# Will this change to a Trainium2 kernel pass its check?

The kernel runs 4 model parts in a row (lintf, samvit, mingru, tinystar) on the 8 cores of one Trainium2 chip. It is written with Tile and Bass and kept as a source tree under src/, which a build step joins into one file. The check builds it, runs it in the instruction-level simulator with the race detector on, and compares the outputs with a reference. The source before the change passes.

## The change

~~~diff
--- a/src/common/consts.py
+++ b/src/common/consts.py
@@ -1,5 +1,3 @@
-from src.common import mm
-from src.common.arena import bank
 from src.common.kit import BF, F32, OP, P
 PLAN = [
     ("const", "ident", [P, P], BF),
@@ -9,10 +7,6 @@
     ("const", "eps5", [P, 1], F32),
     ("const", "eps6", [P, 1], F32),
 ]
-def warm(k, s, n, b, after=(), cols=512):
-    row = k.t["ones"][:, 0:1].broadcast_to([P, cols])
-    mm.chain(s.pe, ((bank(k, b, [P, cols]), k.t["ones"][:], row) for _ in range(n)), after=after)
-    s.holds(k.t["ones"], k.banks[b])
 def make(k, s):
     ident, swap, ones, ones_bd = (k.t[n] for n in ("ident", "swap", "ones", "ones_bd"))
     a = s.pool.memset(ident[:], 0.0)
--- a/src/common/exchange.py
+++ b/src/common/exchange.py
@@ -8,8 +8,7 @@
     "kv": ("sam_k", "sam_v"),
     "hidden_in": ("sam_hh",),
     "sums": ("sam_recv",),
-    "x": ("min_x",),
-    "roots": ("min_r",),
+    "x": ("min_xr",),
     "z": ("min_z",),
     "step": ("tin_hh",),
     "step_sums": ("tin_parts",),
--- a/src/common/kit.py
+++ b/src/common/kit.py
@@ -1,6 +1,7 @@
 from concourse import mybir
 BF = mybir.dt.bfloat16
 F32 = mybir.dt.float32
+WORDS = mybir.dt.int32
 ACT = mybir.ActivationFunctionType
 OP = mybir.AluOpType
 X = mybir.AxisListType.X
--- a/src/common/mm.py
+++ b/src/common/mm.py
@@ -6,6 +6,13 @@
             pe.wait(*marks[0])
         inst = pe.engine.matmul(out, lhsT, rhs, start=i == 0, stop=i == len(mms) - 1)
     return pe.count(inst, last)
+def idle(k, s, n, b, after=()):
+    s.pe.wait(*after)
+    ones, out = k.t["ones"], k.banks[b]
+    for i in range(n):
+        inst = s.pe.engine.matmul(out[:, :], ones[:], ones[:, 0:1].broadcast_to([128, 512]), start=True, stop=True)
+    if n:
+        s.pe.count(inst)
 def transposes(pe, pairs, ident, after=(), last=()):
     pe.wait(*after)
     for out, in_ in pairs:
--- a/src/common/norm.py
+++ b/src/common/norm.py
@@ -14,7 +14,7 @@
         return s.act.activation(out, in_, ACT.Identity, bias=0.0 if b is None else b, scale=g, after=after)
     lane = s.dve if who == "dve" else s.pool
     return lane.tensor_scalar(out, in_, g, b, OP.mult, *([] if b is None else [OP.add]), after=after)
-def feature_norm(k, s, tag, x, xb, h, kts, width, eps, gain, shift, banks, after, share=("dve", "act", "pool")):
+def feature_norm(k, s, tag, x, xb, h, kts, width, eps, gain, shift, banks, after, share=("dve", "act", "pool"), idle=(0, 0, 0)):
     _, nd, n = x.shape
     sq, t, rstd = k.t[f"{tag}_sq"], k.t[f"{tag}_t"], k.t[f"{tag}_rstd"]
     src, m = x, after[0]
@@ -23,9 +23,11 @@
         m = mm.chain(s.pe, ((tot, k.t["ones"][:], xb[:, kt, :]) for kt in kts), after=[after[1]])
         src = k.t[f"{tag}_c"][:]
         m = s.dve.scalar_tensor_tensor(src, spread(tot, nd, n), -1.0 / width, x, OP.mult, OP.add, after=[m, after[0]], last=[k.banks[banks[0]]])
+        mm.idle(k, s, idle[0], banks[1])
     m = s.act.activation(sq[:], src, ACT.Square, after=[m])
     var = bank(k, banks[1], [P, n])
     m = mm.chain(s.pe, ((var, k.t["ones"][:], sq[:, kt, :]) for kt in kts), after=[m], last=[sq])
+    mm.idle(k, s, idle[1], idle[2])
     m = inverse_root(k, s, rstd[:], var, 1.0 / width, eps, [m], last=[k.banks[banks[1]]])
     m = s.dve.tensor_tensor(t[:], src, spread(rstd[:], nd, n), OP.mult, after=[m])
     return [
--- a/src/lintf/mix.py
+++ b/src/lintf/mix.py
@@ -7,20 +7,21 @@
     parts, sbd = k.t["lin_parts"], k.t["lin_sbd"]
     tot = bank(k, plan.TOTAL, [P, KT, 65])
     m = mm.chain(s.pe, ((tot.rearrange("p a b -> p (a b)"), k.t["ident"][:], parts[:, r, :]) for r in range(8)))
-    ksum = s.dve.tensor_copy(k.t["lin_ksum"][:], tot[:, :, 64:65], after=[m], last=[k.t["lin_ksum"]])
-    s.act.copy(sbd[0:64, :, 0:64], tot[0:64, :, 0:64], after=[ksum])
-    s.dve.tensor_copy(sbd[64:128, :, 64:128], tot[64:128, :, 0:64])
-    s.holds(parts, sbd, k.t["ident"], k.banks[plan.TOTAL])
-    return m
-def mixed(k, s, half):
+    ksum = s.dve.tensor_copy(k.t["lin_ksum"][:], tot[:, :, 64:65], after=[m])
+    top = s.act.copy(sbd[0:64, :, 0:64], tot[0:64, :, 0:64], after=[ksum])
+    low = s.dve.tensor_copy(sbd[64:128, :, 64:128], tot[64:128, :, 0:64])
+    s.holds(parts, sbd, k.t["lin_ksum"], k.t["ident"], k.banks[plan.TOTAL])
+    return ksum, top, low
+def mixed(k, s, half, state=(None, None, None)):
     b = plan.REST[half]
     q, qk, r, mix = k.t["lin_q"], k.t["lin_qk"], k.t["lin_r"], k.t["lin_mix"]
     cols = slice(half * N, half * N + N)
-    m = s.dve.tensor_tensor(qk[:], q[:, :, cols], k.t["lin_ksum"][:].broadcast_to([P, KT, N]), OP.mult)
+    m = s.dve.tensor_tensor(qk[:], q[:, :, cols], k.t["lin_ksum"][:].broadcast_to([P, KT, N]), OP.mult, after=[state[0]])
     den, num = bank(k, b["den"], [P, KT * N]), bank(k, b["num"], [P, KT, N])
     m = mm.chain(s.pe, [(den, k.t["ones_bd"][:], qk[:].rearrange("p a b -> p (a b)"))], after=[m])
-    n = mm.chain(s.pe, ((num[:, i, :], k.t["lin_sbd"][:, i, :], q[:, i, cols]) for i in range(KT)))
+    n = mm.chain(s.pe, ((num[:, i, :], k.t["lin_sbd"][:, i, :], q[:, i, cols]) for i in range(KT)), after=state[1:])
     flat = r[:].rearrange("p a b -> p (a b)")
+    mm.idle(k, s, 3 * half, b["out"])
     m = norm.reciprocal(k, s, flat, den, DEN_EPS, [m], last=[k.banks[b["den"]]])
     m = s.dve.tensor_tensor(mix[:], num, r[:], OP.mult, after=[m, n], last=[k.banks[b["num"]]])
     s.holds(q, qk, r, k.t["lin_sbd"], k.t["lin_ksum"], k.t["ones_bd"], k.t[DEN_EPS])
--- a/src/lintf/norm_in.py
+++ b/src/lintf/norm_in.py
@@ -15,6 +15,7 @@
         at = slice(g * 256, g * 256 + 256)
         a = s.dve.tensor_scalar(xn[:, at], x[:, at], mv[:, 0:1], rs[:], OP.subtract, OP.mult, after=[m])
         tp = bank(k, plan.TP[g], [P, 2, P], BF)
+        mm.idle(k, s, 2, plan.TP[g], [m])
         b = mm.transposes(s.pe, ((tp[:, i, :], xn[:, (2 * g + i) * P : (2 * g + i + 1) * P]) for i in range(2)), k.t["ident"][:], after=[a])
         for i in range(2):
             j = 2 * g + i
--- a/src/lintf/query.py
+++ b/src/lintf/query.py
@@ -12,5 +12,6 @@
     m = mm.chain(s.pe, mms)
     flat = "p a b -> p (a b)"
     elu1(k, s, q[:].rearrange(flat), out.rearrange(flat), k.t["lin_min"][:], [m])
+    mm.idle(k, s, 6, plan.REST[1]["num"])
     s.holds(h, q, k.t["lin_min"], k.t["vec_lintf"], k.t["ident"], k.slot_of["lin_wq"], k.banks[plan.Q])
 
--- a/src/lintf/second.py
+++ b/src/lintf/second.py
@@ -8,8 +8,9 @@
     residual = lambda m: (x[:, m * P : (m + 1) * P], k.t["ident"][:, half * N : half * N + N])
     w = mm.column_blocks([k.w["lin_wo"]], KT)
     out, m = project.project(k, s, b["out"], w, lambda kt: mix[:, kt, :], KT, KT, N, "lintf_b_o", residual, ready=lambda kt: [mixed])
+    mm.idle(k, s, half, b["norm"][0])
     xb, xf = project.split_sum(k, s, "lin", out, b["out"], [m])
-    ready = norm.feature_norm(k, s, "lin", x2[:], x2b[:], k.t["lin_hn"], range(KT), WIDTH, EPS, "lintf_g_m", "lintf_b_m", b["norm"], (xf, xb))
+    ready = norm.feature_norm(k, s, "lin", x2[:], x2b[:], k.t["lin_hn"], range(KT), WIDTH, EPS, "lintf_g_m", "lintf_b_m", b["norm"], (xf, xb), idle=(3 * half, 4 * half, b["up"][0]))
     s.holds(x, mix, x2, x2b, *(k.t["lin_" + n] for n in ("sq", "c", "t", "rstd", "hn")), k.t["ident"], k.t["ones"], k.t[EPS], k.t["vec_lintf"], k.t["cols_lintf"], k.slot_of["lin_wo"])
     return xf, ready
 def mlp(k, s, half, xf, ready):
--- a/src/lintf/state.py
+++ b/src/lintf/state.py
@@ -20,6 +20,7 @@
     mv = mm.chain(s.pe, mms)
     mk = elu1(k, s, kk[:], kp, tmp[:], [mk])
     mv = s.act.copy(v[:, :, 0:P], vp.rearrange("p (c n) -> p c n", n=P), after=[mv])
+    marks = []
     for g in range(2):
         sp = bank(k, plan.STATE[g], [P, 2, 129])
         at = slice(2 * g, 2 * g + 2)
@@ -27,6 +28,7 @@
         copy = (s.dve.tensor_copy, s.act.copy)[g]
         copy(part[0:64, at, 0:64], sp[0:64, :, 0:64], after=[m])
         copy(part[64:128, at, 0:64], sp[64:128, :, 64:128])
-        copy(part[:, at, 64:65], sp[:, :, 128:129])
+        marks.append(copy(part[:, at, 64:65], sp[:, :, 128:129]))
     s.holds(k.t["lin_h"], kk, v, part, tmp, k.t["vec_first"], k.t["ident"], k.slot_of["lin_wk"], *(k.banks[b] for b in (plan.K, plan.V, *plan.STATE)))
+    return marks
 
--- a/src/mingru/gates.py
+++ b/src/mingru/gates.py
@@ -1,10 +1,10 @@
 from src.common import mm, vectors
 from src.common.arena import bank
-from src.common.kit import ACT, OP, P
+from src.common.kit import ACT, F32, OP, P
 from src.mingru import plan
 from src.mingru.config import FIRST, FROM, KT, LAST, T
 def project(k, s):
-    x, w = k.t["min_x"], k.w["min_w3"]
+    x, w = k.t["min_xr"], k.w["min_w3"]
     marks = []
     for b, i in ((plan.F, 2), (plan.U, 1), (plan.Y, 0)):
         out = bank(k, b, [P, T])
@@ -14,13 +14,14 @@
 def run(k, s):
     f, u, sd, keep, shut, trail, zs = (k.t["min_" + n] for n in ("f", "u", "s", "keep", "shut", "trail", "zs"))
     mf, mu, my = project(k, s)
-    r = k.t["min_r"][:, 0:FROM, :].rearrange("p r c -> p (r c)")
+    r = k.t["min_xr"][:, 0:FROM, 256:384].bitcast(F32)
+    by_core = lambda t: t.rearrange("p (r c) -> p r c", r=FROM)
     full = lambda b: bank(k, b, [P, T])
-    m = s.dve.tensor_tensor(f[:], full(plan.F), r, OP.mult, after=[mf], last=[k.banks[plan.F]])
+    m = s.dve.tensor_tensor(by_core(f[:]), by_core(full(plan.F)), r, OP.mult, after=[mf], last=[k.banks[plan.F]])
     m = s.act.activation(f[:], f[:], ACT.Tanh, bias=k.t["min_halfb"][:], scale=0.5, after=[m])
     ms = s.pool.tensor_scalar(shut[:], f[:], -0.5, 0.5, OP.mult, OP.add, after=[m])
-    mu = s.dve.tensor_tensor(u[:], full(plan.U), r, OP.mult, after=[mu], last=[k.banks[plan.U]])
-    my = s.dve.tensor_tensor(sd[:], full(plan.Y), r, OP.mult, after=[my], last=[k.banks[plan.Y]])
+    mu = s.dve.tensor_tensor(by_core(u[:]), by_core(full(plan.U)), r, OP.mult, after=[mu], last=[k.banks[plan.U]])
+    my = s.dve.tensor_tensor(by_core(sd[:]), by_core(full(plan.Y)), r, OP.mult, after=[my], last=[k.banks[plan.Y]])
     mk = s.dve.tensor_scalar(keep[:], f[:], 0.5, 0.5, OP.mult, OP.add, after=[m])
     my = s.act.activation(sd[:], sd[:], ACT.Silu, after=[my])
     mu = s.dve.scalar_tensor_tensor(u[:], u[:], vectors.column(k, "mingru_b_u"), shut[:], OP.add, OP.mult, after=[mu, ms])
@@ -28,7 +29,7 @@
     s.dve.wait(m, my)
     for lo, n, a in ((0, FIRST, 0), (8 * FIRST, LAST, FIRST)):
         cut = lambda t: t[:, lo : lo + 8 * n].rearrange("p (s c) -> p s c", s=8)
-        s.dve.tensor_tensor(zs[:, :, a : a + n], cut(trail), cut(sd), OP.mult)
-    s.holds(f, u, sd, keep, shut, trail, zs, k.t["min_r"], k.t["min_halfb"], k.t["cols_mingru"])
-    return mf
+        m = s.dve.tensor_tensor(zs[:, :, a : a + n], cut(trail), cut(sd), OP.mult)
+    s.holds(f, u, sd, keep, shut, trail, zs, k.t["min_halfb"], k.t["cols_mingru"])
+    return m
 
--- a/src/mingru/own.py
+++ b/src/mingru/own.py
@@ -1,8 +1,8 @@
 from concourse.bass import ds
 from src.mingru.config import FIRST, FROM, KT, LAST, N, T
 def run(k, s):
-    x, xt, own = k.t["min_x"], k.t["min_xt"], k.t["min_own"]
-    m = s.pool.tensor_copy(xt[:].rearrange("p k (r c) -> p r k c", r=FROM), x[:, 0:FROM, :].rearrange("p r (k c) -> p r k c", k=KT))
+    x, xt, own = k.t["min_xr"], k.t["min_xt"], k.t["min_own"]
+    m = s.pool.tensor_copy(xt[:].rearrange("p k (r c) -> p r k c", r=FROM), x[:, 0:FROM, 0:256].rearrange("p r (k c) -> p r k c", k=KT))
     s.pool.tensor_copy(own[:, :, 0:FIRST], xt[:, :, ds(k.pid * FIRST, FIRST)], after=[m])
     s.pool.tensor_copy(own[:, :, FIRST:N], xt[:, :, ds(k.pid * LAST + (T - 8 * LAST), LAST)])
     s.holds(x, xt, own)
--- a/src/mingru/plan.py
+++ b/src/mingru/plan.py
@@ -1,10 +1,9 @@
 from src.common.kit import BF, F32, P
 TENSORS = [
-    ("recv", "min_x", [P, 8, 256], BF),
-    ("recv", "min_r", [P, 8, 64], F32),
+    ("recv", "min_xr", [P, 8, 384], BF),
+    ("odd", "min_send", [P, 384], BF, "sam_p"),
     ("recv", "min_z", [P, 8, 40], BF),
     ("odd", "min_ssq", [P, 4, 64], BF),
-    ("odd", "min_srs", [P, 64], F32),
     ("even", "min_xt", [P, 4, 320], BF),
     ("even", "min_own", [P, 4, 40], BF),
     ("const", "min_halfb", [P, 1], F32),
--- a/src/mingru/stats.py
+++ b/src/mingru/stats.py
@@ -1,6 +1,6 @@
 from src.common import mm, norm, vectors
 from src.common.arena import bank
-from src.common.kit import ACT, OP, P
+from src.common.kit import ACT, F32, OP, P
 from src.mingru import plan
 from src.mingru.config import EPS, KT, WIDTH
 def fold_gain(k, s):
@@ -9,11 +9,15 @@
         s.dve.tensor_scalar(w[:, kt], w[:, kt], vectors.column(k, "mingru_g_a", kt), None, OP.mult)
     s.dve.tensor_scalar(k.t["min_halfb"][:], vectors.column(k, "mingru_b_f"), 1.5, 0.5, OP.add, OP.mult)
     s.holds(k.slot_of["min_w3"], k.t["min_halfb"], k.t["cols_mingru"])
-def roots(k, s):
-    y, sq, rs = k.t["sam_y"], k.t["min_ssq"], k.t["min_srs"]
-    m = s.act.activation(sq[:], y[:, 0:KT, :], ACT.Square)
+def sent(k):
+    send = k.t["min_send"]
+    return send[:, 0:256].rearrange("p (a b) -> p a b", a=KT), send[:, 256:384].bitcast(F32)
+def roots(k, s, m):
+    (x, rs), sq = sent(k), k.t["min_ssq"]
+    m = s.act.activation(sq[:], x, ACT.Square, after=[m])
     var = bank(k, plan.STATS, [P, 64])
     m = mm.chain(s.pe, ((var, k.t["ones"][:], sq[:, kt, :]) for kt in range(KT)), after=[m])
-    norm.inverse_root(k, s, rs[:], var, 1.0 / WIDTH, EPS, [m], last=[k.banks[plan.STATS]])
-    s.holds(y, sq, rs, k.t["ones"], k.t[EPS])
+    m = norm.inverse_root(k, s, rs, var, 1.0 / WIDTH, EPS, [m], last=[k.banks[plan.STATS]])
+    s.holds(sq, k.t["min_send"], k.t["ones"], k.t[EPS])
+    return m
 
--- a/src/samvit/project_in.py
+++ b/src/samvit/project_in.py
@@ -5,18 +5,20 @@
 from src.samvit.config import EPS, FOLD, KT, N, SCALE, WIDTH
 def keys_values(k, s):
     y, h = k.t["lin_y1"], k.t["sam_h"]
-    ready = norm.feature_norm(k, s, "sam_a", y[:], y[:], h, FOLD, WIDTH, EPS, "samvit_g_a", "samvit_b_a", plan.NORM_A, (None, None))
+    ready = norm.feature_norm(k, s, "sam_a", y[:], y[:], h, FOLD, WIDTH, EPS, "samvit_g_a", "samvit_b_a", plan.NORM_A, (None, None), idle=(3, 4, plan.K))
     k_all, v_all, wv = k.t["sam_k"], k.t["sam_v"], k.w["sam_wv"]
     out, m = project.project(k, s, plan.K, mm.column_blocks([k.w["sam_wk"]], KT), lambda kt: h[:, kt, :], KT, KT, N, "samvit_b_k", ready=lambda kt: [ready[kt]])
     s.act.copy(k_all[:, 0], out, after=[m], last=[k.banks[plan.K]])
+    marks = []
     for g in range(2):
         b, at = plan.V[g], slice(g * 384, g * 384 + 384)
         out = bank(k, b, [N, 384])
         mms = [vectors.bias_row_mm(k, out[:, c * P : (c + 1) * P], "samvit_b_v", 3 * g + c, N) for c in range(3)]
         m = mm.chain(s.pe, mms + [(out, h[:, kt, :], wv[:, kt, at]) for kt in range(KT)])
-        (s.dve.tensor_copy, s.act.copy)[g](v_all[0:N, at], out, after=[m])
+        marks.append((s.dve.tensor_copy, s.act.copy)[g](v_all[0:N, at], out, after=[m]))
     s.holds(y, h, k_all, v_all, *(k.t["sam_a_" + n] for n in ("sq", "c", "t", "rstd")), *(k.banks[b] for b in plan.V))
     s.holds(*(k.t[n] for n in ("ident", "ones", EPS, "vec_samvit", "cols_samvit")), k.slot_of["sam_wk"], k.slot_of["sam_wv"])
+    return marks
 def queries(k, s):
     h, q = k.t["sam_h"], k.t["sam_q"]
     out, m = project.project(k, s, plan.Q, mm.column_blocks([k.w["sam_wq"]], KT), lambda kt: h[:, kt, :], KT, KT, N, "samvit_b_q")
--- a/src/samvit/second.py
+++ b/src/samvit/second.py
@@ -9,9 +9,10 @@
     w = mm.column_blocks([k.w["sam_wo"]], KT)
     out, m = project.project(k, s, plan.OUT, w, lambda kt: mix[:, kt, :], KT, KT, N, "samvit_b_o", residual, ready=lambda kt: [mixed])
     xb, xf = project.split_sum(k, s, "sam", out, plan.OUT, [m])
-    norm.feature_norm(k, s, "sam", x2[:], x2b[:], hh[:, 0], range(KT), WIDTH, EPS, "samvit_g_m", "samvit_b_m", plan.NORM_M, (xf, xb))
+    ready = norm.feature_norm(k, s, "sam", x2[:], x2b[:], hh[:, 0], range(KT), WIDTH, EPS, "samvit_g_m", "samvit_b_m", plan.NORM_M, (xf, xb), idle=(3, 4, plan.UP[0]))
     s.holds(y, mix, x2, x2b, hh, *(k.t["sam_" + n] for n in ("sq", "c", "t", "rstd")), k.slot_of["sam_wo"])
     s.holds(*(k.t[n] for n in ("ident", "ones", EPS, "vec_samvit", "cols_samvit")))
+    return ready
 def mlp(k, s):
     hh, hid, x2, own, send = (k.t["sam_" + n] for n in ("hh", "hid", "x2", "own", "send"))
     up = mm.column_blocks([k.w["sam_up0"], k.w["sam_up1"]], 6)
@@ -21,12 +22,14 @@
     per = KT // len(outs)
     for g, (out, m) in enumerate(zip(outs, ms)):
         at, b = slice(g * per, g * per + per), [k.banks[plan.DOWN[g]]]
-        m = s.act.copy(send[:, at, :], out[:, :, N : 2 * N], after=[m], last=[send] if g else ())
-        s.dve.tensor_tensor(own[:, at, :], out[:, :, 0:N], x2[:, at, :], OP.add, after=[m], last=b)
+        sent = s.act.copy(send[:, at, :], out[:, :, N : 2 * N], after=[m], last=[send] if g else ())
+        s.dve.tensor_tensor(own[:, at, :], out[:, :, 0:N], x2[:, at, :], OP.add, after=[sent], last=b)
     s.holds(hh, hid, x2, own, k.t["ident"], k.t["vec_samvit"], *(k.slot_of[n] for n in ("sam_up0", "sam_up1", "sam_down0", "sam_down1")))
-def finish(k, s):
-    y = k.t["sam_y"]
-    m = s.dve.tensor_tensor(y[:], k.t["sam_own"][:], k.t["sam_recv"][:], OP.add)
-    s.holds(y, k.t["sam_own"], k.t["sam_recv"])
+    return sent
+def finish(k, s, first, tiles):
+    y, own, recv = k.t["sam_y"], k.t["sam_own"], k.t["sam_recv"]
+    m = s.dve.tensor_tensor(first, own[:, 0:tiles, :], recv[:, 0:tiles, :], OP.add)
+    s.dve.tensor_tensor(y[:], own[:], recv[:], OP.add)
+    s.holds(y, own, recv)
     return m
 
--- a/src/schedule.py
+++ b/src/schedule.py
@@ -1,7 +1,7 @@
 from contextlib import ExitStack
 from src import outputs, setup
 from src.common import arena, consts, exchange, rows, tables, vectors
-from src.common.kit import Kit
+from src.common.kit import WORDS, Kit
 from src.common.section import section
 from src.common.stream import Stream
 from src.lintf import loads as lin_loads
@@ -50,24 +50,20 @@
         tinystar(k, take)
 def lintf(k, take):
     with section(k, "lin_in") as s:
-        stats = norm_in.stats(k, s)
+        m = norm_in.stats(k, s)
         vectors.columns(k, s, "first", 7)
-        state.run(k, s, norm_in.run(k, s, stats))
+        s.sp.wait(*state.run(k, s, norm_in.run(k, s, m)))
+    take(7)
+    vectors.load(k, "mingru", k.sp)
+    vectors.load(k, "tinystar", k.sp)
     exchange.all_gather(k, "state", k.t["lin_parts"][:], k.t["lin_part"][:].rearrange("p a b -> p (a b)"), "R p c -> S p R c")
     with section(k, "lin_q") as s:
         query.run(k, s)
-        consts.warm(k, s, 8, 1)
     for name, b in (("lintf", 2), ("samvit", 3)):
         with section(k, f"cols_{name}") as s:
             vectors.columns(k, s, name, b)
-    with section(k, "lin_state") as s:
-        s.sp.wait(mix.state(k, s))
-    take(11)
-    vectors.load(k, "mingru", k.sp)
-    vectors.load(k, "tinystar", k.sp)
-    take(1)
     with section(k, "lin_attend1") as s:
-        xf, ready = lin_second.attend(k, s, 1, mix.mixed(k, s, 1))
+        xf, ready = lin_second.attend(k, s, 1, mix.mixed(k, s, 1, mix.state(k, s)))
         tables.use(k, "gelu")
         lin_second.mlp(k, s, 1, xf, ready)
     tables.use(k, "ln_exp")
@@ -81,7 +77,8 @@
         s.holds(k.t["lin_rows0"], k.t["ident"])
 def samvit(k, take):
     with section(k, "sam_kv") as s:
-        project_in.keys_values(k, s)
+        s.sp.wait(*project_in.keys_values(k, s))
+    take(4)
     exchange.pair_swap(k, "kv", [(k.t["sam_k"][:, 1], k.t["sam_k"][:, 0]), (k.t["sam_v"][64:128, :], k.t["sam_v"][0:64, :])])
     with section(k, "sam_q") as s:
         project_in.queries(k, s)
@@ -90,28 +87,29 @@
     outputs.send(k, "y0", 1)
     lintf_first_half(k, 0)
     with section(k, "sam_attention") as s:
-        sam_second.attend(k, s, sam_attention.run(k, s))
+        s.sp.wait(*sam_second.attend(k, s, sam_attention.run(k, s)))
+    take(4)
     tables.use(k, "gelu")
     exchange.pair_swap(k, "hidden_in", [(k.t["sam_hh"][:, 1], k.t["sam_hh"][:, 0])])
     lintf_first_half(k, 1)
     outputs.send(k, "y0", 0)
     with section(k, "sam_mlp") as s:
-        sam_second.mlp(k, s)
+        s.sp.wait(sam_second.mlp(k, s))
+    take(1)
     exchange.pair_swap(k, "sums", [(k.t["sam_recv"][:], k.t["sam_send"][:])])
     tables.use(k, "ln_exp")
     with section(k, "min_cols") as s:
         vectors.columns(k, s, "mingru", 0)
     with section(k, "min_gain") as s:
         stats.fold_gain(k, s)
-    with section(k, "sam_finish") as s:
-        sam_second.finish(k, s)
 def mingru(k, take):
     flat = "p a b -> p (a b)"
-    exchange.all_gather(k, "x", k.t["min_x"][:], k.t["sam_y"][:, 0:4, :].rearrange(flat), "R p c -> S p R c")
-    with section(k, "min_roots") as s:
-        stats.roots(k, s)
+    with section(k, "sam_finish") as s:
+        x, _ = stats.sent(k)
+        s.sp.wait(stats.roots(k, s, sam_second.finish(k, s, x, 4)))
+    take(2)
     tables.use(k, "silu")
-    exchange.all_gather(k, "roots", k.t["min_r"][:], k.t["min_srs"][:], "R p c -> S p R c")
+    exchange.all_gather(k, "x", k.t["min_xr"][:].bitcast(WORDS), k.t["min_send"][:].bitcast(WORDS), "R p c -> S p R c")
     with section(k, "sam_rows") as s:
         rows.to_rows(k, s, k.t["sam_y"], k.t["sam_rows"][:], sam_plan.ROWS)
         s.holds(k.t["sam_y"], k.t["sam_rows"], k.t["ident"])
@@ -120,7 +118,7 @@
     outputs.send(k, "y1")
     with section(k, "min_gates") as s:
         s.sp.wait(gates.run(k, s))
-    take(7)
+    take(6)
     outputs.store(k, "y0")
     tables.use(k, "ln_exp")
     exchange.all_to_all(k, "z", k.t["min_z"][:], k.t["min_zs"][:].rearrange(flat), "R p (S c) -> S p R c")
@@ -128,11 +126,10 @@
         own.run(k, s)
     with section(k, "tin_turn") as s:
         tin_keys.turn(k, s, range(6))
+    outputs.store(k, "y1")
     with section(k, "min_second") as s:
         marks = min_second.attend(k, s)
         min_second.mlp(k, s, *marks)
-    take(5)
-    outputs.store(k, "y1")
     tables.use(k, "ln_exp")
 def tinystar(k, take):
     flat = "p a b -> p (a b)"
--- a/src/setup.py
+++ b/src/setup.py
@@ -1,5 +1,5 @@
 from concourse.bass import ds
-from src.common import consts, tables, vectors
+from src.common import consts, mm, tables, vectors
 from src.common.section import section
 from src.samvit import bias as sam_bias
 from src.tinystar import keys as tin_keys
@@ -13,7 +13,8 @@
     tables.use(k, "ln_exp")
     vectors.load(k, "lintf", k.act)
     with section(k, "consts") as s:
-        consts.warm(k, s, 20, 0, [consts.make(k, s)])
+        mm.idle(k, s, 18, 0, [consts.make(k, s)])
+        s.holds(k.banks[0])
     k.dve.memset(k.t["lin_v"][:, :, 128:129], 1.0)
     k.dve.memset(k.t["lin_sbd"][:], 0.0)
     return pid
~~~

## Review

The change merges two gathers into one and moves take calls in src/schedule.py. The question is how src/schedule.py, before the change, sets up the loads and orders the lintf sections and take calls that the change moves.

~~~text
$ cat -n src/schedule.py | sed -n '1,80p'
1	from contextlib import ExitStack
2	from src import outputs, setup
3	from src.common import arena, consts, exchange, rows, tables, vectors
4	from src.common.kit import Kit
5	from src.common.section import section
6	from src.common.stream import Stream
7	from src.lintf import loads as lin_loads
8	from src.lintf import mix, norm_in, query, state
9	from src.lintf import plan as lin_plan
10	from src.lintf import second as lin_second
11	from src.mingru import gates, own, stats
12	from src.mingru import loads as min_loads
13	from src.mingru import plan as min_plan
14	from src.mingru import second as min_second
15	from src.samvit import attention as sam_attention
16	from src.samvit import bias as sam_bias
17	from src.samvit import loads as sam_loads
18	from src.samvit import plan as sam_plan
19	from src.samvit import project_in
20	from src.samvit import second as sam_second
21	from src.tinystar import attention as tin_attention
22	from src.tinystar import keys as tin_keys
23	from src.tinystar import loads as tin_loads
24	from src.tinystar import plan as tin_plan
25	from src.tinystar import queries
26	from src.tinystar import second as tin_second
27	SLOTS = 16
28	PLANS = (consts.PLAN, vectors.PLAN, lin_plan.TENSORS, sam_plan.TENSORS, min_plan.TENSORS, tin_plan.TENSORS)
29	def run(tc, ins, outs):
30	    with ExitStack() as es:
31	        k = Kit(tc, ins, outs)
32	        es.enter_context(arena.placed(k, PLANS, SLOTS))
33	        k.gathers = outputs.gathers(k)
34	        es.enter_context(exchange.opened(k, k.gathers))
35	        es.enter_context(tc.manual_schedule())
36	        stream = Stream(k)
37	        loads = [*lin_loads.loads(ins), *sam_loads.loads(ins), *min_loads.loads(ins), *tin_loads.loads(ins)]
38	        loads.insert(16, tin_loads.past(ins, "k"))
39	        loads.insert(22, tin_loads.past(ins, "v"))
40	        loads = iter(loads)
41	        take = lambda n: stream.run(next(loads) for _ in range(n))
42	        pid = setup.first(k)
43	        take(3)
44	        sam_bias.load(k, k.sp, pid)
45	        vectors.load(k, "samvit", k.sp)
46	        setup.zeros(k)
47	        lintf(k, take)
48	        samvit(k, take)
49	        mingru(k, take)
50	        tinystar(k, take)
51	def lintf(k, take):
52	    with section(k, "lin_in") as s:
53	        stats = norm_in.stats(k, s)
54	        vectors.columns(k, s, "first", 7)
55	        state.run(k, s, norm_in.run(k, s, stats))
56	    exchange.all_gather(k, "state", k.t["lin_parts"][:], k.t["lin_part"][:].rearrange("p a b -> p (a b)"), "R p c -> S p R c")
57	    with section(k, "lin_q") as s:
58	        query.run(k, s)
59	        consts.warm(k, s, 8, 1)
60	    for name, b in (("lintf", 2), ("samvit", 3)):
61	        with section(k, f"cols_{name}") as s:
62	            vectors.columns(k, s, name, b)
63	    with section(k, "lin_state") as s:
64	        s.sp.wait(mix.state(k, s))
65	    take(11)
66	    vectors.load(k, "mingru", k.sp)
67	    vectors.load(k, "tinystar", k.sp)
68	    take(1)
69	    with section(k, "lin_attend1") as s:
70	        xf, ready = lin_second.attend(k, s, 1, mix.mixed(k, s, 1))
71	        tables.use(k, "gelu")
72	        lin_second.mlp(k, s, 1, xf, ready)
73	    tables.use(k, "ln_exp")
74	def lintf_first_half(k, part, marks=None):
75	    if part == 0:
76	        with section(k, "lin_attend0") as s:
77	            return lin_second.attend(k, s, 0, mix.mixed(k, s, 0))
78	    with section(k, "lin_mlp0") as s:
79	        m = lin_second.mlp(k, s, 0, None, [None] * 4)
80	        rows.to_rows(k, s, k.t["lin_y0"], k.t["lin_rows0"][:], lin_plan.REST[0]["rows"], [m])
~~~

Old take counts are 3 (line 43), 11 (65), 1 (68), 7 and 5, sum 27; the new ones are 3, 7, 4, 4, 1, 2 and 6, also 27. The question is how src/common/stream.py issues a load, and on which waits.

~~~text
$ cat -n src/common/stream.py | sed -n '1,37p'
1	from math import prod
2	from src.common.arena import SLOT
3	from src.common.kit import P
4	PATTERNS = {1: ("p (a) -> p a",), 2: ("p (a b) -> p a b",), 3: ("p (a b c) -> p a b c",)}
5	def whole(src, *shape):
6	    return [(lambda v: v, src)], shape
7	def cols(w, lo=0, hi=None):
8	    hi = w.shape[1] if hi is None else hi
9	    return whole(w[:, lo:hi].rearrange("(k p) n -> p k n", p=P), w.shape[0] // P, hi - lo)
10	def rows(w, lo, hi):
11	    return whole(w[lo * P : hi * P, :].rearrange("(k p) n -> p k n", p=P), hi - lo, w.shape[1])
12	def side_by_side(*ws):
13	    kk, n = ws[0].shape
14	    pieces = [(lambda v, i=i: v[:, :, i, :], w[:, :].rearrange("(k p) n -> p k n", p=P)) for i, w in enumerate(ws)]
15	    return pieces, (kk // P, len(ws), n)
16	class Stream:
17	    def __init__(self, k):
18	        self.k, self.next = k, 0
19	        self.sems = [k.tc.alloc_semaphore(f"slot{i}") for i in range(len(k.slots))]
20	    def load(self, group):
21	        k, i = self.k, self.next % len(self.k.slots)
22	        slot, at, n, done = k.slots[i], 0, 0, {}
23	        with k.tc.tile_critical(name=f"load{self.next}", done=done):
24	            for name, (pieces, shape) in group:
25	                size = prod(shape)
26	                view = slot[:, at : at + size].rearrange(*PATTERNS[len(shape)], **dict(zip("abc", shape)))
27	                for select, src in pieces:
28	                    k.sp.dma_start(out=select(view), in_=src).then_inc(self.sems[i], 16)
29	                    n += 16
30	                k.w[name], k.slot_of[name] = view, slot
31	                at += size
32	            assert at <= SLOT, group
33	            done[(self.sems[i], n)] = [slot[:]]
34	        self.next += 1
35	    def run(self, groups):
36	        for group in groups:
37	            self.load(group)
~~~

In src/schedule.py the change moves the take calls before exchanges. The question is what holds registers in a section of src/common/section.py and what its per-engine lanes count.

~~~text
$ cat -n src/common/section.py | sed -n '1,41p'
1	from contextlib import contextmanager
2	NAMES = ("pe", "act", "dve", "pool")
3	class Lane:
4	    def __init__(self, name, engine, sem, done):
5	        self.engine, self.sem, self.done, self.n, self.passed = engine, sem, done, 0, {}
6	        self.serial = name == "pool"
7	    def wait(self, *marks):
8	        for lane, n in filter(None, marks):
9	            if self.passed.get(id(lane), 0) < n:
10	                self.engine.wait_ge(lane.sem, n)
11	                self.passed[id(lane)] = n
12	    def count(self, inst, last=()):
13	        inst.then_inc(self.sem, 1)
14	        self.n += 1
15	        if last:
16	            self.done.setdefault((self.sem, self.n), []).extend(t[:] for t in last)
17	        return self, self.n
18	    def __getattr__(self, name):
19	        call = getattr(self.engine, name)
20	        def counted(*args, after=(), last=(), **kw):
21	            self.wait(*after, (self, self.n) if self.serial else None)
22	            return self.count(call(*args, **kw), last)
23	        return counted
24	class Section:
25	    def __init__(self, k):
26	        self.done, self.held = {}, []
27	        self.lanes = [Lane(n, getattr(k, n), k.sems[n], self.done) for n in NAMES]
28	        self.pe, self.act, self.dve, self.pool = self.lanes
29	        self.sp = Lane("sp", k.sp, None, self.done)
30	    def holds(self, *tensors):
31	        self.held += [t[:] for t in tensors]
32	    def close(self):
33	        for lane in self.lanes:
34	            if lane.n:
35	                self.done.setdefault((lane.sem, lane.n), []).extend(self.held)
36	@contextmanager
37	def section(k, name):
38	    s = Section(k)
39	    with k.tc.tile_critical(name=name, done=s.done):
40	        yield s
41	        s.close()
~~~

The schedule lines showed placement through arena.placed with 16 slots at line 32. The question is how src/common/arena.py places const, recv, odd and even tiles and what the optional fifth plan field, sam_p in the changed plan, means.

~~~text
$ cat -n src/common/arena.py | sed -n '1,51p'
1	from contextlib import contextmanager
2	from src.common.kit import BF, F32, P
3	PRIVATE = ("const", "recv", "keys")
4	SHARED = ("even", "odd")
5	SLOT = 4608
6	def size_of(shape, dtype):
7	    n = 4 if dtype == F32 else 2
8	    for s in shape[1:]:
9	        n *= s
10	    return (n + 31) // 32 * 32
11	def layout(plans, slots):
12	    end = {r: 0 for r in PRIVATE + SHARED}
13	    spots = {}
14	    for plan in plans:
15	        at = {r: end[r] if r in PRIVATE else 0 for r in end}
16	        for region, name, shape, dtype, *over in plan:
17	            assert name not in spots, name
18	            if over:
19	                spots[name] = spots[over[0]]
20	                continue
21	            spots[name] = (region, at[region])
22	            at[region] += size_of(shape, dtype)
23	        for r in end:
24	            end[r] = max(end[r], at[r])
25	    base, total = {}, slots * SLOT * 2
26	    for r in PRIVATE + SHARED:
27	        base[r], total = total, total + end[r]
28	    return {name: base[region] + at for name, (region, at) in spots.items()}, total
29	@contextmanager
30	def placed(k, plans, slots):
31	    nc = k.nc
32	    spots, total = layout(plans, slots)
33	    with nc.sbuf_tensor("arena", [P, total // 2], BF) as arena:
34	        base = nc.lookup_mloc(arena).addr
35	        for plan in plans:
36	            for _, name, shape, dtype, *_ in plan:
37	                k.t[name] = nc.alloc_sbuf_tensor_at(name, list(shape), dtype, offset=base + spots[name])
38	        k.slots = [nc.alloc_sbuf_tensor_at(f"slot{i}", [P, SLOT], BF, offset=base + i * SLOT * 2) for i in range(slots)]
39	        k.banks = [nc.alloc_psum_tensor(f"bank{i}", [P, 512], F32) for i in range(8)]
40	        yield
41	def bank(k, i, shape, dtype=F32, base=0):
42	    n = 1
43	    for s in shape[1:]:
44	        n *= s
45	    ap = k.banks[i][:, :]
46	    if dtype == BF:
47	        ap = ap.bitcast(BF)
48	    ap = ap[base : base + shape[0], 0:n]
49	    if len(shape) == 3:
50	        ap = ap.rearrange("p (a b) -> p a b", a=shape[1])
51	    return ap
~~~

arena.py gives a tile with a fifth field the address of that named tile without reserving bytes (lines 18 to 20), so min_send lies on sam_p. The question is which samvit tiles lie at and beside sam_p in src/samvit/plan.py, with shapes and regions.

~~~text
$ cat -n src/samvit/plan.py | sed -n '1,35p'
1	from src.common.kit import BF, F32, P
2	TENSORS = [
3	    ("const", "sam_rev", [P, P], BF),
4	    ("odd", "sam_pb", [P, 6, 2, 64], BF),
5	    ("odd", "sam_h", [P, 6, 64], BF),
6	    ("recv", "sam_k", [P, 2, 6, 64], BF),
7	    ("recv", "sam_v", [P, 768], BF),
8	    ("odd", "sam_q", [P, 6, P], BF),
9	    ("odd", "sam_mx", [P, 6], F32),
10	    ("odd", "sam_p", [P, 6, P], BF),
11	    ("odd", "sam_pt", [P, 6, P], BF),
12	    ("odd", "sam_hid", [P, 12, P], BF, "sam_p"),
13	    ("odd", "sam_rinv", [P, 6, 64], F32),
14	    ("odd", "sam_t", [P, 6, 64], F32, "sam_rinv"),
15	    ("odd", "sam_mix", [P, 6, 64], BF),
16	    ("odd", "sam_send", [P, 6, 64], BF, "sam_mix"),
17	    ("odd", "sam_x2", [P, 6, 64], F32),
18	    ("odd", "sam_a_c", [P, 4, 64], F32, "sam_x2"),
19	    ("odd", "sam_x2b", [P, 6, 64], BF),
20	    ("odd", "sam_a_sq", [P, 4, 64], BF, "sam_x2b"),
21	    ("odd", "sam_sq", [P, 6, 64], BF),
22	    ("odd", "sam_c", [P, 6, 64], F32),
23	    ("odd", "sam_a_t", [P, 4, 64], F32, "sam_c"),
24	    ("odd", "sam_own", [P, 6, 64], F32, "sam_c"),
25	    ("odd", "sam_rstd", [P, 64], F32),
26	    ("odd", "sam_a_rstd", [P, 64], F32, "sam_rstd"),
27	    ("recv", "sam_hh", [P, 2, 6, 64], BF),
28	    ("recv", "sam_recv", [P, 6, 64], BF),
29	    ("odd", "sam_y", [P, 6, 64], BF),
30	    ("odd", "sam_rows", [64, 768], BF, "sam_q"),
31	]
32	NORM_A, K, V, Q = (4, 5), 6, (7, 4), 5
33	S, PT, DEN, MIX = (6, 7), (4, 5), 0, 1
34	OUT, NORM_M = 2, (3, 0)
35	UP, DOWN, ROWS = (4, 5, 6), (7, 1), 2
~~~

arena.py starts each plan at 0 in the shared regions even and odd (line 15), so lintf tiles share bytes with later plans. The question is which tiles and banks src/lintf/plan.py names, for the banks that mm.idle now writes.

~~~text
$ cat -n src/lintf/plan.py | sed -n '1,34p'
1	from src.common.kit import BF, F32, P
2	TENSORS = [
3	    ("even", "lin_x", [P, 512], BF),
4	    ("even", "lin_st", [P, 6], F32),
5	    ("even", "lin_mv", [P, 2], F32),
6	    ("even", "lin_rs", [P, 1], F32),
7	    ("even", "lin_xn", [P, 512], BF),
8	    ("even", "lin_h", [P, 4, P], BF),
9	    ("even", "lin_min", [P, 512], F32),
10	    ("even", "lin_k", [P, 512], BF),
11	    ("even", "lin_v", [P, 4, 129], BF),
12	    ("even", "lin_part", [P, 4, 65], BF),
13	    ("recv", "lin_parts", [P, 8, 260], BF),
14	    ("even", "lin_q", [P, 4, P], BF),
15	    ("even", "lin_sbd", [P, 4, P], BF),
16	    ("even", "lin_ksum", [P, 4, 1], F32),
17	    ("even", "lin_qk", [P, 4, 64], BF),
18	    ("even", "lin_r", [P, 4, 64], F32, "lin_xn"),
19	    ("even", "lin_mix", [P, 4, 64], BF),
20	    ("even", "lin_x2", [P, 4, 64], F32),
21	    ("even", "lin_x2b", [P, 4, 64], BF),
22	    ("even", "lin_sq", [P, 4, 64], BF),
23	    ("even", "lin_c", [P, 4, 64], F32),
24	    ("even", "lin_t", [P, 4, 64], F32, "lin_v"),
25	    ("even", "lin_rstd", [P, 64], F32),
26	    ("even", "lin_hn", [P, 4, 64], BF),
27	    ("even", "lin_hid", [P, 16, 64], BF, "lin_min"),
28	    ("even", "lin_y0", [P, 4, 64], BF),
29	    ("even", "lin_y1", [P, 4, 64], BF),
30	    ("even", "lin_rows0", [64, 512], BF, "lin_k"),
31	    ("even", "lin_rows1", [64, 512], BF, "lin_h"),
32	]
33	TP, K, V, STATE, Q, TOTAL = (0, 1), 2, 3, (4, 5), 6, 7
34	REST = {1: dict(den=0, num=1, out=2, norm=(3, 4), up=(5, 6), down=7, rows=0), 0: dict(den=0, num=1, out=2, norm=(3, 0), up=(1, 2), down=3, rows=0)}
~~~

No take may overwrite slot i minus 16 before its readers, and no reader may precede its load; sam_p starts at 1536+768+1536+32 = 3872 in odd and sam_hid covers it to 6944. The question is which weights src/lintf/loads.py streams, in which order.

~~~text
$ grep -rnE 'whole|cols\(|rows\(|side_by_side|return|past|\]$|\[$' src/lintf/loads.py
3:    yield [("lin_wk", cols(ins["lintf_w_k"])), ("lin_wv", cols(ins["lintf_w_v"]))]
4:    yield [("lin_wq", cols(ins["lintf_w_q"])), ("lin_wo", cols(ins["lintf_w_o"]))]
6:        yield [(f"lin_up{i}", cols(ins["lintf_w_mup"], i * 1024, i * 1024 + 1024))]
8:        yield [(f"lin_down{i}", rows(ins["lintf_w_mdown"], i * 8, i * 8 + 8))]
~~~

The order of the streamed weights decides which slot each load overwrites. The question is which weights the samvit and tinystar loads stream, and which places in src/ read k.w or hold slot_of.

~~~text
$ grep -rnE 'k\.w\[|slot_of\[|^    return \[|^        (\[|\()|^        \(?\"|yield|^def (loads|past)' src
src/outputs.py:15:    return [(lambda r: r * 12, k.t["tin_rows"][:])]
src/tinystar/queries.py:13:    w = mm.column_blocks([k.w["tin_wq"]], KT)
src/tinystar/queries.py:24:    s.holds(h, qs, q, k.t["swap"], k.t["ident"], k.t["vec_tinystar"], k.slot_of["tin_wq"], k.banks[plan.SWAP])
src/tinystar/queries.py:27:    h, kn, vn, wk, wv, vec = (*(k.t["tin_" + n] for n in ("h", "kn", "vn")), k.w["tin_wk"], k.w["tin_wv"], k.t["vec_tinystar"])
src/tinystar/queries.py:36:    s.holds(kn, vn, k.slot_of["tin_wk"])
src/tinystar/attention.py:49:    main, tail = k.w["tin_v"].rearrange("p b (j e) -> p b j e", e=64), k.w["tin_v_tail"]
src/tinystar/attention.py:62:    s.holds(vn, rinv, mix, low, p, k.t["ones"], k.t["ident"], k.slot_of["tin_v"])
src/tinystar/loads.py:6:def past(ins, c):
src/tinystar/loads.py:8:    return [(f"tin_{c}", main), (f"tin_{c}_tail", tail)]
src/tinystar/loads.py:9:def loads(ins):
src/tinystar/loads.py:10:    yield [("tin_wq", cols(ins["tinystar_w_q"]))]
src/tinystar/loads.py:11:    yield [("tin_wk", cols(ins["tinystar_w_k"])), ("tin_wv", cols(ins["tinystar_w_v"]))]
src/tinystar/loads.py:12:    yield [("tin_wo", cols(ins["tinystar_w_o"]))]
src/tinystar/loads.py:13:    yield [("tin_up0", cols(ins["tinystar_w_up"])), ("tin_down0", rows(ins["tinystar_w_down"], 0, 3))]
src/tinystar/keys.py:18:    main, tail, kt, tt = k.w["tin_k"].rearrange("p b (j e) -> p b j e", e=64), k.w["tin_k_tail"], k.t["tin_kt"], k.t["tin_tt"]
src/tinystar/keys.py:29:    s.holds(kt, tt, k.t["ident"], k.slot_of["tin_k"], *(k.banks[b] for b in plan.TURN))
src/tinystar/second.py:9:    w = mm.column_blocks([k.w["tin_wo"]], KT)
src/tinystar/second.py:13:    s.holds(y, mix, x2, x2b, hn, *(k.t["tin_" + n] for n in ("sq", "c", "t", "rstd")), k.slot_of["tin_wo"])
src/tinystar/second.py:17:    up, down = mm.column_blocks([k.w["tin_up0"]], HT), mm.row_blocks([k.w["tin_down0"]], HT)
src/tinystar/second.py:23:        (s.dve.tensor_copy, s.act.copy)[g](dst, out.rearrange("p m (r c) -> p m r c", c=N), after=[m], last=[k.banks[plan.DOWN[g]]])
src/tinystar/second.py:24:    s.holds(k.t["tin_hh"], hid, part, k.t["ident"], k.t["vec_tinystar"], k.slot_of["tin_up0"])
src/samvit/project_in.py:9:    k_all, v_all, wv = k.t["sam_k"], k.t["sam_v"], k.w["sam_wv"]
src/samvit/project_in.py:10:    out, m = project.project(k, s, plan.K, mm.column_blocks([k.w["sam_wk"]], KT), lambda kt: h[:, kt, :], KT, KT, N, "samvit_b_k", ready=lambda kt: [ready[kt]])
src/samvit/project_in.py:17:        (s.dve.tensor_copy, s.act.copy)[g](v_all[0:N, at], out, after=[m])
src/samvit/project_in.py:19:    s.holds(*(k.t[n] for n in ("ident", "ones", EPS, "vec_samvit", "cols_samvit")), k.slot_of["sam_wk"], k.slot_of["sam_wv"])
src/samvit/project_in.py:22:    out, m = project.project(k, s, plan.Q, mm.column_blocks([k.w["sam_wq"]], KT), lambda kt: h[:, kt, :], KT, KT, N, "samvit_b_q")
src/samvit/project_in.py:25:    s.holds(h, q, k.t["ident"], k.t["vec_samvit"], k.slot_of["sam_wq"], k.banks[plan.Q])
src/samvit/loads.py:2:def loads(ins):
src/samvit/loads.py:4:        yield [("sam_w" + w, cols(ins["samvit_w_" + w]))]
src/samvit/loads.py:5:    yield [("sam_wo", cols(ins["samvit_w_o"]))]
src/samvit/loads.py:7:        yield [(f"sam_up{i}", cols(ins["samvit_w_up"], i * 768, i * 768 + 768))]
src/samvit/loads.py:9:        yield [(f"sam_down{i}", rows(ins["samvit_w_down"], i * 6, i * 6 + 6))]
src/samvit/second.py:9:    w = mm.column_blocks([k.w["sam_wo"]], KT)
src/samvit/second.py:13:    s.holds(y, mix, x2, x2b, hh, *(k.t["sam_" + n] for n in ("sq", "c", "t", "rstd")), k.slot_of["sam_wo"])
src/samvit/second.py:17:    up = mm.column_blocks([k.w["sam_up0"], k.w["sam_up1"]], 6)
src/samvit/second.py:18:    down = mm.row_blocks([k.w["sam_down0"], k.w["sam_down1"]], 6)
src/samvit/second.py:26:    s.holds(hh, hid, x2, own, k.t["ident"], k.t["vec_samvit"], *(k.slot_of[n] for n in ("sam_up0", "sam_up1", "sam_down0", "sam_down1")))
src/common/mm.py:17:            yield (out(m), w(kt, m), x(kt), ready(kt)) if ready and i == 0 else (out(m), w(kt, m), x(kt))
src/common/norm.py:31:    return [
src/common/section.py:40:        yield s
(75 lines in all)
~~~

The list in the lintf loads gives load 1 as lin_wq and lin_wo. The question is what docs/ says on tile_critical, done, and semaphores in it.

~~~text
$ grep -rnE 'tile_critical|done=|manual_schedule' docs
(library or docs, not printed)
~~~

The docs grep pointed to 02-tile.md lines 118 to 176. Query's idle bank 1 is not held; the question is what a section does with tensors that done leaves out.

~~~text
$ cat -n docs/trainium-docs/programming-models/02-tile.md | sed -n '116,186p'
(library or docs, not printed)
~~~

By line 154, Tile orders accesses to aliases (placed by alloc_sbuf_tensor_at on shared bytes under different names) at the edges of a section with done=. By line 160, an access to a tensor that done= leaves out waits for all earlier work if the body writes the tensor or it was placed by hand. The question is when banks 4, 5, 0 and 1 of sam_attention are last read and under which marks, since the change makes PE idle into banks 0 and 4 there.

~~~text
$ cat -n src/samvit/attention.py | sed -n '1,37p'
1	from src.common import mm, norm
2	from src.common.arena import bank
3	from src.common.kit import ACT, BF, OP, P, X
4	from src.samvit import plan
5	from src.samvit.config import KT, N
6	PER = 3
7	def scores(k, s, g):
8	    q, keys, pb, mx, p = (k.t["sam_" + n] for n in ("q", "k", "pb", "mx", "p"))
9	    at = slice(PER * g, PER * g + PER)
10	    out = bank(k, plan.S[g], [P, PER, P])
11	    mms = [(out[:, i, :], k.t["sam_rev"][:], pb[:, PER * g + i]) for i in range(PER)]
12	    mms += [(out[:, i, :], q[:, PER * g + i, :], keys[:, :, PER * g + i, :]) for i in range(PER)]
13	    m = mm.chain(s.pe, mms)
14	    m = s.dve.tensor_reduce(mx[:, at], out, X, OP.max, negate=True, after=[m])
15	    for i in range(PER):
16	        j = PER * g + i
17	        m = s.act.activation(p[:, j, :], out[:, i, :], ACT.Exp, bias=mx[:, j : j + 1], after=[m], last=[k.banks[plan.S[g]]] if i == PER - 1 else ())
18	    return m
19	def flipped(k, s, g, ready, copy):
20	    p, pt = k.t["sam_p"], k.t["sam_pt"]
21	    at = slice(PER * g, PER * g + PER)
22	    tp = bank(k, plan.PT[g], [P, PER, P], BF)
23	    m = mm.transposes(s.pe, ((tp[:, i, :], p[:, PER * g + i, :]) for i in range(PER)), k.t["ident"][:], after=[ready])
24	    return copy(pt[:, at, :], tp, after=[m], last=[k.banks[plan.PT[g]]])
25	def run(k, s):
26	    pt, v, rinv, mix = k.t["sam_pt"], k.t["sam_v"], k.t["sam_rinv"], k.t["sam_mix"]
27	    ready = [scores(k, s, g) for g in range(2)]
28	    flat = [flipped(k, s, 0, ready[0], s.dve.tensor_copy), flipped(k, s, 1, ready[1], s.act.copy)]
29	    out, den = bank(k, plan.MIX, [P, KT, N]), bank(k, plan.DEN, [P, KT, N])
30	    for a in (0, 64):
31	        md = mm.chain(s.pe, [(den[a : a + 64], k.t["ones"][:, a : a + 64], pt[:, :, a : a + 64])], after=flat)
32	    for a in (0, 64):
33	        m = mm.chain(s.pe, ((out[a : a + 64, i, :], v[:, 128 * i + a : 128 * i + a + 64], pt[:, i, a : a + 64]) for i in range(KT)))
34	    md = norm.reciprocal(k, s, rinv[:], den, None, [md], last=[k.banks[plan.DEN]])
35	    m = s.dve.tensor_tensor(mix[:], out, rinv[:], OP.mult, after=[m, md], last=[k.banks[plan.MIX]])
36	    s.holds(*(k.t["sam_" + n] for n in ("q", "k", "v", "pb", "mx", "p", "pt", "rinv", "rev")), k.t["ident"], k.t["ones"])
37	    return m
~~~

Attention.py shows PE waits for both PT copies at line 31 and den read before mix, so idle on banks 0 and 4 follows these reads. The question is which sections of src/lintf name ones, TOTAL, banks or PSUM holds, in particular query.py and lintf/second.py.

~~~text
$ grep -rnE 'holds\(|"ones"|last=\[|def idle|pe\.wait|plan\.Q|b\["(up|down|out|norm)"\]' src/lintf
src/lintf/mix.py:10:    ksum = s.dve.tensor_copy(k.t["lin_ksum"][:], tot[:, :, 64:65], after=[m], last=[k.t["lin_ksum"]])
src/lintf/mix.py:13:    s.holds(parts, sbd, k.t["ident"], k.banks[plan.TOTAL])
src/lintf/mix.py:24:    m = norm.reciprocal(k, s, flat, den, DEN_EPS, [m], last=[k.banks[b["den"]]])
src/lintf/mix.py:25:    m = s.dve.tensor_tensor(mix[:], num, r[:], OP.mult, after=[m, n], last=[k.banks[b["num"]]])
src/lintf/mix.py:26:    s.holds(q, qk, r, k.t["lin_sbd"], k.t["lin_ksum"], k.t["ones_bd"], k.t[DEN_EPS])
src/lintf/query.py:9:    out = bank(k, plan.Q, [P, KT, P])
src/lintf/query.py:15:    s.holds(h, q, k.t["lin_min"], k.t["vec_lintf"], k.t["ident"], k.slot_of["lin_wq"], k.banks[plan.Q])
src/lintf/norm_in.py:23:    s.holds(x, st, mv, rs, xn, h, *(k.banks[b] for b in plan.TP), k.t["ident"], k.t["cols_first"], k.t[EPS])
src/lintf/state.py:31:    s.holds(k.t["lin_h"], kk, v, part, tmp, k.t["vec_first"], k.t["ident"], k.slot_of["lin_wk"], *(k.banks[b] for b in (plan.K, plan.V, *plan.STATE)))
src/lintf/second.py:10:    out, m = project.project(k, s, b["out"], w, lambda kt: mix[:, kt, :], KT, KT, N, "lintf_b_o", residual, ready=lambda kt: [mixed])
src/lintf/second.py:11:    xb, xf = project.split_sum(k, s, "lin", out, b["out"], [m])
src/lintf/second.py:12:    ready = norm.feature_norm(k, s, "lin", x2[:], x2b[:], k.t["lin_hn"], range(KT), WIDTH, EPS, "lintf_g_m", "lintf_b_m", b["norm"], (xf, xb))
src/lintf/second.py:13:    s.holds(x, mix, x2, x2b, *(k.t["lin_" + n] for n in ("sq", "c", "t", "rstd", "hn")), k.t["ident"], k.t["ones"], k.t[EPS], k.t["vec_lintf"], k.t["cols_lintf"], k.slot_of["lin_wo"])
src/lintf/second.py:20:    marks = gelu.up(k, s, lambda kt: h[:, kt, :], ready, up, KT, HT, N, "lintf_b_mup", b["up"], hid)
src/lintf/second.py:21:    (out,), (m,) = gelu.down(k, s, hid, marks, down, HT, KT, N, "lintf_b_mdown", [b["down"]])
src/lintf/second.py:22:    m = s.dve.tensor_tensor(y[:], out, k.t["lin_x2"][:], OP.add, after=[m, xf], last=[k.banks[b["down"]]])
src/lintf/second.py:23:    s.holds(h, hid, y, k.t["lin_x2"], k.t["ident"], k.t["vec_lintf"], *(k.slot_of[n] for n in ("lin_up0", "lin_up1", "lin_down0", "lin_down1")))
~~~

The second.py lines show lin_attend holding ones. The question is whether the changed kernel passes its check.

## Verdict

1. The change merges gathers x and roots into min_xr, places min_send on sam_p, moves takes behind SP waits, merges lin_state into lin_attend1 and adds idle matmuls.
2. Memory: min_send starts at odd byte 1536+768+1536+32 = 3872, on dead sam_hid, which second.py line 26 holds. At the edges of a section with done=, Tile orders accesses to tensors that alloc_sbuf_tensor_at placed on shared bytes under different names (02-tile.md line 154). min_ssq ends at 512 and sam_rows at 2304+1536 = 3840.
3. Streams: takes still sum to 27. Indices 16 and 17 reuse slots 0 and 1 after lin_in, lin_q and lin_attend0; index 18 reuses slot 2 after lin_mlp0.
4. SP waits: for a semaphore listed in done=, Tile raises the body's own wait_ge by the count at entry, and an increment waits for the previous section's count to be complete (line 157), so the monotonic waits hold.
5. State: PE waits for top and low before num, so bank 7 is free before down; DVE waits for ksum.
6. Idle banks: attention.py line 31 makes PE wait for the PT copies, and den is read before mix.
7. Weightiest: lin_q leaves bank 1 and ones, and norm_in.py leaves ones, out of done. By line 160, the drains stay when some tensor written in the context, or placed through alloc_sbuf_tensor_at, is missing from done=; accesses to such a missing tensor come behind all earlier work where the body writes it or where its placement was manual. The moved SP waits name marks of their own section, so no earlier wait needs a later increment; this likely costs time only.
8. Open: the int32 and strided F32 bitcasts were not traced to their rules; they are likely accepted, since offsets divide by four bytes.

Forecast: passes.

## The check

~~~text
tile_stack_lintf_samvit_mingru_tinystar.py: 48 modules, 1383 lines
Relative error of output 0 in the simulator: 2.576e-03
Relative error of output 1 in the simulator: 3.557e-03
Relative error of output 2 in the simulator: 4.623e-03
Relative error of output 3 in the simulator: 5.171e-03
1 passed
~~~

## What the pass rests on

The check printed 1 passed, with relative errors of 2.576e-03 to 5.171e-03 for outputs 0 to 3. Merging lin_state into lin_attend1 puts the writes of lin_sbd and the matmuls that read it in one body, and between the instructions of a body Tile adds no waits (02-tile.md line 118). The question is whether the wait on top alone orders the ACT copy before the num chain.

In src/lintf/mix.py, state writes lin_sbd rows 0 to 63 on ACT (mark top) and rows 64 to 127 on DVE (mark low), and mixed reads lin_sbd on PE in the num chain of the same section. The den chain already waits for qk, which DVE issues after low, so low likely stays ordered. With top alone removed from the waits of num, nothing in the lines read orders the ACT copy before the PE read. The race detector should report RaceCondition on lin_sbd between ACT and PE.

~~~diff
--- a/src/lintf/mix.py
+++ b/src/lintf/mix.py
@@ -19,7 +19,7 @@
     m = s.dve.tensor_tensor(qk[:], q[:, :, cols], k.t["lin_ksum"][:].broadcast_to([P, KT, N]), OP.mult, after=[state[0]])
     den, num = bank(k, b["den"], [P, KT * N]), bank(k, b["num"], [P, KT, N])
     m = mm.chain(s.pe, [(den, k.t["ones_bd"][:], qk[:].rearrange("p a b -> p (a b)"))], after=[m])
-    n = mm.chain(s.pe, ((num[:, i, :], k.t["lin_sbd"][:, i, :], q[:, i, cols]) for i in range(KT)), after=state[1:])
+    n = mm.chain(s.pe, ((num[:, i, :], k.t["lin_sbd"][:, i, :], q[:, i, cols]) for i in range(KT)), after=state[2:])
     flat = r[:].rearrange("p a b -> p (a b)")
     mm.idle(k, s, 3 * half, b["out"])
     m = norm.reciprocal(k, s, flat, den, DEN_EPS, [m], last=[k.banks[b["den"]]])
~~~

Forecast: data race; the build should succeed, and the simulator run should stop with RaceCondition on lin_sbd, an ACT write of rows 0 to 63 against a PE matmul read in lin_attend1.

~~~text
tile_stack_lintf_samvit_mingru_tinystar.py: 48 modules, 1383 lines
E   concourse.bass_interp.WorkerRaceCondition: Worker process crashed during simulation: 1 (exit code 1), 2 (exit code 1), 3 (exit code 1), 4 (exit code 1), 5 (exit code 1), 7 (exit code 1), 8 (exit code 1)
E   Worker 1 raised bass_rust.RaceCondition: Single-core race (core 0)
E   READ(timed_kernel/lin_sbd_122) without proper synchronization with prior op WRITE(timed_kernel/lin_sbd_122) which is Activation instruction #21, but this READ is only synchronized with Activation instructions through #20.
E   Prior Instruction I-573 : ACT TensorCopy wait:S[DVE_88]>=7 out=[dt.bfloat16@timed_kernel/lin_sbd_122_set:[[512, 64], [128, 4], [1, 64]]] in=[dt.float32@bank7_set:[[512, 64], [65, 4], [1, 64]]]  update:S[lane_act]++1 layer=timed_kernel
E   Current Instruction I-579 :  PE Matmult wait:S[lane_act]>=10 out=[dt.float32@bank1_set:[[512, 128], [1, 64]]] in=[dt.bfloat16@timed_kernel/lin_q_121_set+64:[[512, 128], [1, 64]], dt.bfloat16@timed_kernel/lin_sbd_122_set:[[512, 128], [1, 128]]] start_tensor_calc=True stop_tensor_calc=False tile_size=(128, 128) tile_position=(0, 0)  layer=timed_kernel
E   Prior WRITE AP: PhysicalAccessPattern(ap=[[512, 64], [128, 4], [1, 64]], offset=0, dtype=dt.bfloat16, dynamic_ap_info=None, memref='timed_kernel/lin_sbd_122', memsetref='timed_kernel/lin_sbd_122_set', shape_register=None, bass_ap=None)
E   Current READ AP: PhysicalAccessPattern(ap=[[512, 128], [1, 128]], offset=0, dtype=dt.bfloat16, dynamic_ap_info=None, memref='timed_kernel/lin_sbd_122', memsetref='timed_kernel/lin_sbd_122_set', shape_register=None, bass_ap=None)
E   Shadow view of prior WRITE:224
E   Shadow view of current READ:233
E   Prior Instruction Traceback:
E     File "test_sim_stack_lintf_samvit_mingru_tinystar.py", line 1161, in test_tile_stack_lintf_samvit_mingru_tinystar
E       _rtest()
E     File "test_sim_stack_lintf_samvit_mingru_tinystar.py", line 867, in test_tile_stack_lintf_samvit_mingru_tinystar
E       _ret = tile_stack_lintf_samvit_mingru_tinystar_kernel(tc, ins, outs)
E     File "src/main.py:6, in tile_stack_lintf_samvit_mingru_tinystar_kernel
E       schedule__run(tc, ins, outs)
E     File "src/schedule.py:47, in schedule__run
E       schedule__lintf(k, take)
E     File "src/schedule.py:66, in schedule__lintf
E       xf, ready = lintf_second__attend(k, s, 1, lintf_mix__mixed(k, s, 1, lintf_mix__state(k, s)))
E     File "src/lintf/mix.py:11, in lintf_mix__state
E       top = s.act.copy(sbd[0:64, :, 0:64], tot[0:64, :, 0:64], after=[ksum])
E     File "src/common/section.py:22, in counted
E       return self.count(call(*args, **kw), last)
E   Current Instruction Traceback:
E     File "test_sim_stack_lintf_samvit_mingru_tinystar.py", line 1161, in test_tile_stack_lintf_samvit_mingru_tinystar
E       _rtest()
E     File "test_sim_stack_lintf_samvit_mingru_tinystar.py", line 867, in test_tile_stack_lintf_samvit_mingru_tinystar
E       _ret = tile_stack_lintf_samvit_mingru_tinystar_kernel(tc, ins, outs)
E     File "src/main.py:6, in tile_stack_lintf_samvit_mingru_tinystar_kernel
E       schedule__run(tc, ins, outs)
E     File "src/schedule.py:47, in schedule__run
E       schedule__lintf(k, take)
E     File "src/schedule.py:66, in schedule__lintf
E       xf, ready = lintf_second__attend(k, s, 1, lintf_mix__mixed(k, s, 1, lintf_mix__state(k, s)))
E     File "src/lintf/mix.py:22, in lintf_mix__mixed
E       n = common_mm__chain(s.pe, ((num[:, i, :], k.t["lin_sbd"][:, i, :], q[:, i, cols]) for i in range(lintf_config__KT)), after=state[2:])
E     File "src/common/mm.py:7, in common_mm__chain
E       inst = pe.engine.matmul(out, lhsT, rhs, start=i == 0, stop=i == len(mms) - 1)
E   caused by RuntimeError: in instruction I-579: OpDebugInfo(OpDebugInfoData { op_name: None, tensorizer_id: None, filename: Some("tile_stack_lintf_samvit_mingru_tinystar.py"), lineno: Some(266), bass_funcname: Some("common_mm__chain"), kernel_name: Some("test_tile_stack_lintf_samvit_mingru_tinystar:timed_kernel"), 
E   (The other workers' errors are in this exception's `raised`, and on stderr.)
1 failed
~~~

## Why

The changed kernel puts the ACT and DVE copies into lin_sbd and the PE num chain that reads it in one section, lin_attend1; between the instructions of a section body Tile adds no waits (02-tile.md), and the chain waits for the marks top and low through after=state[1:]. That version passed. With after=state[2:], which drops top, the run stopped with RaceCondition: the PE read was synchronized with Activation only through #20, while the ACT copy was #21. The runs isolate this wait alone, not low, the placement of min_send on sam_p, the moved take calls or the idle matmuls.

The PE read of lin_sbd in lin_attend1 held with the copies in the earlier section lin_state, which listed the tile in holds, and with both marks inside one section, and raced with top removed.

Read before the verdict: src/schedule.py:1-80, src/common/stream.py:1-37, src/common/section.py:1-41, src/common/arena.py:1-51, src/samvit/plan.py:1-35, src/lintf/plan.py:1-34, docs/trainium-docs/programming-models/02-tile.md:116-186, src/samvit/attention.py:1-37.
